# Will this change to a Trainium2 kernel pass its check?

The kernel runs 3 model parts in a row (whispe, codegen350, persimmon) on the 8 cores of one Trainium2 chip. It is written with Tile and Bass and kept as a source tree under src/, which a build step joins into one file. The check builds it, runs it in the instruction-level simulator with the race detector on, and compares the outputs with a reference. The source before the change passes.

## The change

~~~diff
--- a/src/codegen350/attention.py
+++ b/src/codegen350/attention.py
@@ -5,7 +5,7 @@
 def attention(env, st, pool, b):
     a, nc = env.arena, env.nc
     rings = (Ring(a, [f"c.{n}{i}" for i in range(2)]) for n in ("p", "pt"))
-    pipe = Pipeline(env, pool, Banks(a, (0, 1), "c_s"), Banks(a, (2,), "c_t"), *rings, ("act", "dve"))
+    pipe = Pipeline(env, pool, Banks(a, (0, 1), "c_s"), Banks(a, (2,), "c_t"), *rings)
     both = a.bank(3, [P, 2, P], F32, "c_m")
     units = []
     for qt in (2 * b + 1, 2 * b):
--- a/src/codegen350/mlp.py
+++ b/src/codegen350/mlp.py
@@ -1,5 +1,5 @@
 from src.common.arena import Banks
-from src.common.env import ACT, ALU, BF16, P, RANKS
+from src.common.env import ACT, BF16, P, RANKS
 from src.common.mlp import Partial, hidden, total
 from src.codegen350 import config as C
 def _cols(b):
@@ -19,10 +19,13 @@
         st, x = self.st, self.env.exchange
         yield from self.sum.add([(st.w_o[:, 0, :], st.mix[:, _cols(self.b)])], False, True)
         x.scatter(x.inbox.parts[self.b][:], self.part[:].rearrange("p s f -> p (s f)"))
-def finish(env, st, b, bank):
+def finish(env, st, y0, b, bank):
+    own = slice(b * C.BLOCK, (b + 1) * C.BLOCK)
     ps, sums = env.arena.norm_bank(bank, "c_sum")
-    total(env, ps.rearrange("p k i -> p (k i)"), env.exchange.inbox.parts[b], env.consts.ident)
-    env.nc.vector.tensor_tensor(st.y1[:, :, b * C.BLOCK : (b + 1) * C.BLOCK], ps, st.resid[:, b, :, :], op=ALU.add)
+    total(env, ps, env.exchange.inbox.parts[b][:].rearrange("p r (k i) -> p r k i", i=C.BLOCK), env.consts.ident, [y0[:, :, own]])
+    for ct in range(C.KT):
+        env.bias.onto_features("c.b_down", ps[:, ct, :], ct, True)
+    env.nc.vector.tensor_copy(st.y1[:, :, own], ps)
     return sums
 def rows_out(env, st, bank):
     nc, y1 = env.nc, env.exchange.inbox.y1
--- a/src/codegen350/norm_in.py
+++ b/src/codegen350/norm_in.py
@@ -1,9 +1,7 @@
-from src.common.env import ALU, P
 from src.common.norms import norm_columns
 from src.codegen350 import config as C
 def norm_in(env, st, pool, y0, b, sums):
     x = y0[:, :, b * C.BLOCK : (b + 1) * C.BLOCK]
     yield from norm_columns(env, pool, sums, st.h_own[:, b, :, :], x, x, C.EPS)
     env.exchange.gather(env.exchange.inbox.h[b][:].rearrange("p r k i -> p r (k i)"), st.h_own[:, b, :, :].rearrange("p k i -> p (k i)"))
-    env.nc.gpsimd.tensor_tensor(st.resid[:, b, :, :], x, st.cols.col("b_down").unsqueeze(2).broadcast_to([P, C.KT, C.BLOCK]), op=ALU.add)
 
--- a/src/codegen350/setup.py
+++ b/src/codegen350/setup.py
@@ -9,7 +9,8 @@
     st = State()
     w = lambda n: env.ins["codegen350_" + n]
     sec = env.stream.section("codegen_small")
-    st.rows, st.spans = load_rows(const, sec, {k: w(k) for k in ("g_a", "b_a", "b_up", "b_down")}, "c", None)
+    st.rows, st.spans = load_rows(const, sec, {k: w(k) for k in ("g_a", "b_a", "b_up")}, "c", None)
+    env.bias.add_load(sec, "c.b_down", w("b_down"), None)
     st.tables = {}
     for n in ("cos", "sin"):
         st.tables[n] = const.tile([P, C.TT, C.ROTATED // 2], BF16, name=f"{n}_rows")
@@ -22,9 +23,9 @@
     st.w_kqv = env.arena.place("c.w_kqv", [P, C.KT, 3 * P], BF16)
     src = lambda n: w(n).rearrange("(t p) n -> p t n", p=P)
     sec.group(st.w_kqv, [(st.w_kqv[:, :, n * P : (n + 1) * P], src(f"w_{x}")) for n, x in enumerate("kqv")])
-    for n in ("w_up", "w_o", "w_down"):
-        setattr(st, n, sec.weight(f"c.{n}", w(n)))
-    sec.issue(depth=4)
+    for n, pieces in (("w_up", 4), ("w_o", 1), ("w_down", 4)):
+        setattr(st, n, sec.weight(f"c.{n}", w(n), pieces))
+    sec.issue(depth=3)
 def turn(env, st, const, pool):
     nc = env.nc
     st.cols = turn_rows(env, const, env.arena.bank(7, [P, 128], BF16, "cols"), st.rows, st.spans, "c")
@@ -56,7 +57,6 @@
 def place(env, st):
     a = env.arena
     st.h_own = a.place("c.h_own", [P, C.BLOCKS, C.KT, C.BLOCK], BF16)
-    st.resid = a.place("c.resid", [P, C.BLOCKS, C.KT, C.BLOCK], F32)
     st.q, st.k, st.mix = (a.place(f"c.{n}", [P, C.TOKENS], BF16) for n in ("q", "k", "mix"))
     st.v = a.place("c.v", [P, C.TT, P], BF16)
     st.hid = a.place("c.hid", [P, C.HT, C.TOKENS], BF16)
--- a/src/common/arena.py
+++ b/src/common/arena.py
@@ -13,11 +13,11 @@
 _W2 = _row(_end(_W1), ("c.w_kqv", 6144), ("c.w_o", 2048), ("c.w_up", 8192), ("c.w_down", 8192))
 _W3 = _row(_end(_W2), ("p.w_up", 32768), ("p.w_down", 32768))
 _HID = _row(0, *[(f"w.hid{b}", 2048) for b in BLOCKS])
-_P_ACT = _row(_W1["w.w_o"][0], ("p.hid", 4096), ("p.resid", 2048), ("p.xn_own", 512), ("p.twice", 1024))
+_P_ACT = _row(_W1["w.w_o"][0], ("p.hid", 4096), ("p.xn_own", 512), ("p.twice", 1024))
 _IN = _row(_end(_W3), *[(f"in.mix{b}", 512) for b in BLOCKS], *[(f"in.h{b}", 4096) for b in BLOCKS], *[(f"in.parts{b}", 4096) for b in BLOCKS], ("in.cols", 1024))
 _FRONT = _row(_end(_IN), *[(f"w.x{t}", 2048) for t in range(6)], ("w.q", 1536), ("w.k", 1536), ("w.v", 1536), ("w.h", 12288))
 _SOFT = _row(_end(_IN), *[(f"w.p{i}", 1536) for i in BLOCKS], *[(f"w.pt{i}", 1536) for i in BLOCKS])
-_C_ACT = _row(_end(_IN), ("c.h_own", 1024), ("c.resid", 2048), ("c.q", 1024), ("c.k", 1024), ("c.v", 1024), ("c.mix", 1024), ("c.hid", 4096),
+_C_ACT = _row(_end(_IN), ("c.h_own", 1024), ("c.q", 1024), ("c.k", 1024), ("c.v", 1024), ("c.mix", 1024), ("c.hid", 4096),
               *[(f"c.p{i}", 1024) for i in range(2)], *[(f"c.pt{i}", 1024) for i in range(2)], ("c.y1", 1024))
 _PART = _row(_FRONT["w.h"][0], ("part0", 4096), ("part1", 4096), ("w.rows", 2048), ("c.rows", 2048))
 _BACK = _row(_end(_FRONT), *[(f"w.mix{b}", 512) for b in BLOCKS], ("w.x1", 3072), *[(f"w.h2_own{b}", 512) for b in BLOCKS], ("w.y0", 1536), ("w.own", 2048))
--- a/src/common/env.py
+++ b/src/common/env.py
@@ -8,5 +8,5 @@
         self.tc, self.nc = tc, tc.nc
         self.ins, self.outs = ins, outs
         self.rank = None
-        self.consts = self.arena = self.exchange = self.stream = None
+        self.consts = self.bias = self.arena = self.exchange = self.stream = None
 
--- a/src/common/fold.py
+++ b/src/common/fold.py
@@ -4,9 +4,12 @@
     for t in range(w.shape[2] // P):
         for kt in range(k_tiles):
             env.nc.tensor.matmul(ps[:, t : t + 1], w[:, kt, t * P : (t + 1) * P], bias[:, kt : kt + 1], start=kt == 0, stop=kt == k_tiles - 1)
-def fold_gain(env, w, gain):
+def fold_gain(env, w, gain, engine="dve"):
     for kt in range(w.shape[1]):
-        env.nc.vector.tensor_scalar(w[:, kt, :], w[:, kt, :], gain[:, kt : kt + 1], None, op0=ALU.mult)
+        if engine == "pool":
+            env.nc.gpsimd.tensor_scalar(w[:, kt, :], w[:, kt, :], gain[:, kt : kt + 1], 1.0, op0=ALU.mult, op1=ALU.mult)
+        else:
+            env.nc.vector.tensor_scalar(w[:, kt, :], w[:, kt, :], gain[:, kt : kt + 1], None, op0=ALU.mult)
         yield
 def fold_twice(env, w, gain):
     half = w.shape[1] // 2
--- a/src/common/mlp.py
+++ b/src/common/mlp.py
@@ -34,7 +34,8 @@
             nc.scalar.copy(dst, src)
         else:
             nc.vector.tensor_copy(dst, src)
-def total(env, ps, parts, ident):
-    for r in range(8):
-        env.nc.tensor.matmul(ps, ident[:], parts[:, r, :], start=r == 0, stop=r == 7)
+def total(env, ps, parts, ident, more=()):
+    terms = [parts[:, r, :] for r in range(8)] + list(more)
+    for n, term in enumerate(terms):
+        env.nc.tensor.matmul(ps, ident[:], term, start=n == 0, stop=False, skip_group_check=True)
 
--- a/src/common/softmax.py
+++ b/src/common/softmax.py
@@ -6,9 +6,9 @@
         self.e = slice(head * head_dim, (head + 1) * head_dim)
         self.tiles = keys // P
 class Pipeline:
-    def __init__(self, env, pool, scores, turns, p, pt, copies):
+    def __init__(self, env, pool, scores, turns, p, pt):
         self.env, self.pool = env, pool
-        self.scores, self.turns, self.p, self.pt, self.copies, self.n = scores, turns, p, pt, copies, 0
+        self.scores, self.turns, self.p, self.pt = scores, turns, p, pt
     def score(self, u):
         nc, c = self.env.nc, self.env.consts
         u.s = self.scores.take([P, u.keys], F32)
@@ -35,11 +35,7 @@
         for rt in range(u.tiles):
             nc.tensor.transpose(turned[:, rt, :], u.p[:, rt * P : (rt + 1) * P], self.env.consts.ident[:])
         u.pt = self.pt.take([P, u.tiles, P], BF16)
-        self.n += 1
-        if self.copies[self.n % len(self.copies)] == "act":
-            nc.scalar.copy(u.pt[:], turned[:])
-        else:
-            nc.vector.tensor_copy(u.pt[:], turned[:])
+        nc.scalar.copy(u.pt[:], turned[:])
     def mix(self, u):
         for rt in range(u.tiles):
             self.env.nc.tensor.matmul(u.out()[u.e, :], u.v[:, rt, u.e], u.pt[:, rt, :], start=rt == 0, stop=rt == u.tiles - 1)
--- a/src/common/vectors.py
+++ b/src/common/vectors.py
@@ -25,13 +25,17 @@
     env.nc.vector.tensor_copy(tile[:], bank[:, :at])
     env.nc.vector.tensor_copy(exact[:], bank[:, :at])
     return Columns(tile, exact, spans)
-def load_row(pool, section, ap, name, queue):
-    tile = pool.tile([1, ap.shape[0]], BF16, name=name)
-    section.add(tile, tile[:], ap.rearrange("(o n) -> o n", o=1), queue)
-    return tile
-def spread_row(env, pool, ps, row, name):
-    env.nc.tensor.matmul(ps, env.consts.ones[:1, :], row[:], start=True, stop=True)
-    tile = pool.tile([P, row.shape[1]], F32, name=name)
-    env.nc.vector.tensor_copy(tile[:], ps)
-    return tile
+class BiasRows:
+    def __init__(self, env, pool, width):
+        self.env, self.tile, self.at = env, pool.tile([97, width], BF16, name="bias_rows"), {}
+    def add_load(self, section, name, ap, queue):
+        at = self.at[name] = 32 * len(self.at), ap.shape[0]
+        section.group(self.tile, [(self.tile[at[0] : at[0] + 1, : at[1]], ap.rearrange("(o n) -> o n", o=1))], queue)
+    def onto_features(self, name, ps, t, stop):
+        at, _ = self.at[name]
+        ones = self.env.consts.ones[at : at + 1, : ps.shape[1]]
+        self.env.nc.tensor.matmul(ps, self.tile[at : at + 1, t * P : (t + 1) * P], ones, start=False, stop=stop, skip_group_check=True)
+    def onto_tokens(self, name, ps, stop):
+        at, n = self.at[name]
+        self.env.nc.tensor.matmul(ps, self.env.consts.ones[at : at + 1, :], self.tile[at : at + 1, :n], start=False, stop=stop, skip_group_check=True)
 
--- a/src/persimmon/finish.py
+++ b/src/persimmon/finish.py
@@ -1,24 +1,20 @@
-from src.common.env import ALU, BF16, F32, P, RANKS
+from src.common.env import F32, P, RANKS
 from src.common.mlp import total
 from src.persimmon import config as C
 def send_residual(env, st, y1):
     for half in range(2):
         env.nc.gpsimd.tensor_copy(st.twice[:, half, :, :], y1)
     env.exchange.scatter(env.exchange.inbox.cols[:].rearrange("p r k i -> p r (k i)"), st.twice[:].rearrange("p h k i -> p (h k i)"))
-def residual(env, st, bank):
-    nc = env.nc
-    nc.gpsimd.tensor_copy(st.x_flat[:].rearrange("p k (r i) -> p k r i", i=C.BLOCK), env.exchange.inbox.cols[:].rearrange("p r k i -> p k r i"))
-    ps = env.arena.bank(bank, [P, C.TT, 2, P], BF16, "p_res")
-    for tt in range(C.TT):
-        for k in range(2):
-            nc.tensor.transpose(ps[:, tt, k, :], st.x_flat[:, k, tt * P : (tt + 1) * P], env.consts.ident[:])
-    bias = st.b_down[:].unsqueeze(1).broadcast_to([P, C.TT, C.COLS])
-    nc.vector.tensor_tensor(st.resid[:], ps[:].rearrange("p t k q -> p t (k q)"), bias, op=ALU.add)
+def take_residual(env, st):
+    env.nc.gpsimd.tensor_copy(st.x_flat[:].rearrange("p k (r i) -> p k r i", i=C.BLOCK), env.exchange.inbox.cols[:].rearrange("p r k i -> p k r i"))
 def finish(env, st, tt, bank):
     nc, box = env.nc, env.exchange.inbox
     ps = env.arena.bank(bank, [P, C.COLS], F32, "p_sum")
     total(env, ps[:], box.parts[1 + tt], env.consts.ident)
-    nc.vector.tensor_tensor(st.y2[:, tt, :], ps[:], st.resid[:, tt, :], op=ALU.add)
+    env.bias.onto_tokens("p.b_down", ps[:], False)
+    for k in range(2):
+        nc.tensor.matmul(ps[:, k * P : (k + 1) * P], st.x_flat[:, k, tt * P : (tt + 1) * P], env.consts.ident[:], start=False, stop=k == 1, skip_group_check=True)
+    nc.vector.tensor_copy(st.y2[:, tt, :], ps[:])
     whole = box.h[tt][:].rearrange("p r k i -> p r (k i)")
     out = env.outs[2][tt * P : (tt + 1) * P, :].rearrange("p (r c) -> p r c", r=RANKS)
     env.exchange.to_zero(box.h[tt][:], lambda r: whole[:, r, :], st.y2[:, tt, :], lambda: nc.sync.dma_start(out, whole))
--- a/src/persimmon/setup.py
+++ b/src/persimmon/setup.py
@@ -1,6 +1,6 @@
 from src.common.env import ALU, BF16, F32, P
 from src.common.fold import fold_bias, fold_twice
-from src.common.vectors import load_row, load_rows, spread_row, turn_rows
+from src.common.vectors import load_rows, turn_rows
 from src.persimmon import config as C
 class State:
     pass
@@ -9,18 +9,17 @@
     w = lambda n: env.ins["persimmon_" + n]
     sec = env.stream.section("persimmon_small")
     st.rows, st.spans = load_rows(const, sec, {k: w(k) for k in ("g_m", "b_m", "b_up")}, "p", None)
-    st.b_down_row = load_row(const, sec, w("b_down"), "p_b_down_row", None)
+    env.bias.add_load(sec, "p.b_down", w("b_down"), None)
     sec.issue()
     return st
 def load(env, st):
     w = lambda n: env.ins["persimmon_" + n]
     sec = env.stream.section("persimmon")
     for n in ("w_up", "w_down"):
-        setattr(st, n, sec.weight(f"p.{n}", w(n), 8))
-    sec.issue(depth=3)
+        setattr(st, n, sec.weight(f"p.{n}", w(n), 16 if n == "w_up" else 8))
+    sec.issue(depth=2)
 def turn(env, st, const):
     st.cols = turn_rows(env, const, env.arena.bank(7, [P, 128], BF16, "cols"), st.rows, st.spans, "p")
-    st.b_down = spread_row(env, const, env.arena.bank(7, [P, C.COLS], F32, "spread")[:], st.b_down_row, "p_b_down")
 def fold(env, st, const):
     ps = env.arena.bank(7, [P, C.HT], F32, "fold")
     fold_bias(env, ps, st.w_up, st.cols.exact("b_m"))
@@ -31,7 +30,6 @@
 def place(env, st):
     a = env.arena
     st.hid = a.place("p.hid", [P, C.HT, C.TOKENS], BF16)
-    st.resid = a.place("p.resid", [P, C.TT, C.COLS], F32)
     st.xn_own = a.place("p.xn_own", [P, C.KH, C.BLOCK], BF16)
     st.twice = a.place("p.twice", [P, 2, C.KH, C.BLOCK], BF16)
     st.x_flat = a.place("p.x_flat", [P, 2, C.TOKENS], BF16)
--- a/src/schedule.py
+++ b/src/schedule.py
@@ -7,6 +7,7 @@
 from src.common.exchange import Exchange
 from src.common.order import chain, drain, play, weave
 from src.common.stream import Stream
+from src.common.vectors import BiasRows
 from src.persimmon import finish as p_finish
 from src.persimmon import mlp as p_mlp
 from src.persimmon import norm_in as p_norm
@@ -18,7 +19,7 @@
 from src.whispe import qkv as w_qkv
 from src.whispe import setup as w_setup
 def run(env, stack, const, pool):
-    env.stream = Stream(env)
+    env.stream, env.bias = Stream(env), BiasRows(env, const, 1024)
     w, c, p = w_setup.load(env, const), c_setup.load_small(env, const), p_setup.load_small(env, const)
     c_setup.load(env, c)
     p_setup.load(env, p)
@@ -31,38 +32,54 @@
         whispe_attention(env, const, pool, w, att)
         whispe_mlp(env, const, pool, w, c, p)
         codegen(env, const, pool, w, c, p)
-        persimmon(env, p, c)
+        persimmon(env, w, c, p)
 def part(env, n):
     return env.arena.place(f"part{n % 2}", [P, RANKS, 256], BF16)
 def whispe_front(env, const, pool, w):
-    norm, project = w_norm.NormIn(env, w, pool), w_qkv.Project(env, w)
-    for tt in range(3):
+    norm, project, warm = w_norm.NormIn(env, w, pool), w_qkv.Project(env, w), env.consts.warm
+    w_setup.turn_gains(env, w, const)
+    norm.moments(0)
+    norm.normalize(0)
+    norm.moments(1)
+    norm.normalize(1)
+    for tt in (2, 3, 4):
         norm.moments(tt)
-    for third in range(3):
-        norm.turn(third)
-        if third == 0:
-            w_setup.turn(env, w, const)
-        norm.affine(third)
-        for tt in range(2 * third + 3, min(6, 2 * third + 5)):
-            norm.moments(tt)
-        project.turned("k", third)
-        if third < 2:
-            project.turned("q", third)
-            project.values(third)
+    norm.turn(0, 2)
+    warm(env, 2)
+    norm.affine(0)
+    w_setup.turn(env, w, const)
+    norm.normalize(2)
+    norm.normalize(3)
+    norm.moments(5)
+    project.turned("k", 0)
+    project.turned("q", 0)
+    project.values(0)
+    norm.turn(1, 2)
+    norm.affine(1)
+    norm.normalize(4)
+    norm.normalize(5)
+    project.turned("k", 1)
+    project.turned("q", 1)
+    project.values(1)
+    norm.turn(2, 2)
+    warm(env, 3)
+    norm.affine(2)
+    project.turned("k", 2)
     att = w_attention.attention(env, w, pool, (1, 0, 2))
     play(att)
     project.values(2)
     project.turned("q", 2)
-    w_merge.turn_input(env, w)
     return att
 def whispe_attention(env, const, pool, w, att):
     fold = w_setup.fold(env, w, const)
-    play((att, 2), fold, att, (fold, 2), att, (fold, 2), att, (fold, 2), att, (fold, 2), att)
+    play((att, 2), fold)
+    for _ in range(5):
+        play(att, fold)
     merge = w_merge.merge(env, w, pool, 1)
-    play(att, merge, att, merge, att, merge, (att, 2))
+    play(att, fold, merge, att, merge, att, merge, (att, 2))
     merge = w_merge.merge(env, w, pool, 0)
-    play(merge, att, merge, att, merge)
-    drain(att)
+    play(fold, merge, att, merge, att, merge)
+    drain(att, fold)
 def whispe_mlp(env, const, pool, w, c, p):
     weave(chain(w_mlp.up(env, w, 1), w_mlp.down(env, w, 1, part(env, 0))), w_merge.merge(env, w, pool, 2), first=1)
     c_setup.turn(env, c, const, pool)
@@ -92,7 +109,7 @@
     weave(c_attention.attention(env, c, pool, 1), down[1].mlp())
     drain(down[1].attention())
     weave(w_mlp.down(env, w, 2, part(env, 0)), fold)
-    sums = c_mlp.finish(env, c, 1, 7)
+    sums = c_mlp.finish(env, c, w.y0, 1, 7)
     p_setup.place(env, p)
     y1 = c.y1[:, :, 32:64]
     weave(p_norm.norm_in(env, p, pool, y1, sums), project.queries(0))
@@ -104,10 +121,10 @@
     weave(p_mlp.up(env, p), att)
     w_mlp.rows_out(env, w, 0)
     drain(down[0].mlp(), down[0].attention())
-def persimmon(env, p, c):
-    p_finish.residual(env, p, 6)
+def persimmon(env, w, c, p):
+    p_finish.take_residual(env, p)
     drain(p_mlp.down(env, p, 0))
-    c_mlp.finish(env, c, 0, 6)
+    c_mlp.finish(env, c, w.y0, 0, 6)
     c_mlp.rows_out(env, c, 7)
     drain(p_mlp.down(env, p, 1))
     p_finish.finish(env, p, 0, 2)
--- a/src/whispe/attention.py
+++ b/src/whispe/attention.py
@@ -5,7 +5,7 @@
 def attention(env, st, pool, blocks):
     a, nc = env.arena, env.nc
     rings = (Ring(a, [f"w.{n}{i}" for i in range(3)]) for n in ("p", "pt"))
-    pipe = Pipeline(env, pool, Banks(a, (0, 2), "w_s"), Banks(a, (4, 5), "w_t"), *rings, ("act", "dve", "act"))
+    pipe = Pipeline(env, pool, Banks(a, (0, 2), "w_s"), Banks(a, (4, 5), "w_t"), *rings)
     units, banks = [], {}
     for b in blocks:
         for qt in (2 * b, 2 * b + 1):
@@ -22,5 +22,5 @@
             nc.vector.tensor_scalar(out, src, st.cols.col("b_v"), None, op0=ALU.add)
             if first:
                 env.exchange.scatter(env.exchange.inbox.mix[b][:], st.mix[b][:].rearrange("p s i -> p (s i)"))
-    return pipe.run(units, after, {-1: 4, 0: 5, 1: 2, 2: 2, 3: 1, 4: 1})
+    return pipe.run(units, after, {-1: 3, 0: 5, 1: 2, 2: 2, **{i: 1 for i in range(3, 12)}})
 
--- a/src/whispe/merge.py
+++ b/src/whispe/merge.py
@@ -1,23 +1,19 @@
-from src.common.env import ALU, BF16, P
+from src.common.env import BF16, P
 from src.common.norms import norm_columns
 from src.whispe import config as C
-def turn_input(env, st):
-    nc = env.nc
-    ps = env.arena.bank(7, [P, C.KT, C.OWN], BF16, "own")
-    for kt in range(C.KT):
-        nc.tensor.transpose(ps[:, kt, :], st.own[:, kt * P : (kt + 1) * P], env.consts.ident[: C.OWN, : C.OWN])
-    nc.vector.tensor_tensor(st.x1[:], ps[:], st.cols.col("b_o").unsqueeze(2).broadcast_to([P, C.KT, C.OWN]), op=ALU.add)
 def merge(env, st, pool, b):
     nc, box = env.nc, env.exchange.inbox
     own = slice(b * C.BLOCK, (b + 1) * C.BLOCK)
     y, sums = env.arena.norm_bank(7, "w_y")
     for ct in range(C.KT):
+        cols = slice(ct * P, (ct + 1) * P)
+        nc.tensor.matmul(y[:, ct, :], st.own[:, cols], env.consts.ident[: C.OWN, own], start=True, stop=False, skip_group_check=True)
+        env.bias.onto_features("w.b_o", y[:, ct, :], ct, False)
         for r in range(C.KT):
-            nc.tensor.matmul(y[:, ct, :], st.w_o[:, r, ct * P : (ct + 1) * P], box.mix[b][:, r, :], start=r == 0, stop=r == C.KT - 1)
+            nc.tensor.matmul(y[:, ct, :], st.w_o[:, r, cols], box.mix[b][:, r, :], start=False, stop=r == C.KT - 1, skip_group_check=True)
     near = pool.tile([P, C.KT, C.BLOCK], BF16, name="x1_near")
-    nc.vector.tensor_tensor(near[:], y, st.x1[:, :, own], op=ALU.add)
-    nc.vector.tensor_tensor(st.x1[:, :, own], y, st.x1[:, :, own], op=ALU.add)
+    nc.vector.tensor_copy(near[:], y)
+    nc.scalar.copy(st.x1[:, :, own], y)
     yield from norm_columns(env, pool, sums, st.h2_own[b][:], st.x1[:, :, own], near[:], C.EPS)
     env.exchange.gather(box.h[b][:].rearrange("p r k i -> p r (k i)"), st.h2_own[b][:].rearrange("p k i -> p (k i)"))
-    nc.gpsimd.tensor_tensor(st.x1[:, :, own], st.x1[:, :, own], st.cols.col("b_down").unsqueeze(2).broadcast_to([P, C.KT, C.BLOCK]), op=ALU.add)
 
--- a/src/whispe/mlp.py
+++ b/src/whispe/mlp.py
@@ -14,6 +14,8 @@
     own = slice(b * C.BLOCK, (b + 1) * C.BLOCK)
     ps, sums = env.arena.norm_bank(bank, "w_sum")
     total(env, ps.rearrange("p k i -> p (k i)"), env.exchange.inbox.parts[b], env.consts.ident)
+    for ct in range(C.KT):
+        env.bias.onto_features("w.b_down", ps[:, ct, :], ct, True)
     env.nc.vector.tensor_tensor(st.y0[:, :, own], ps, st.x1[:, :, own], op=ALU.add)
     return sums
 def rows_out(env, st, bank):
--- a/src/whispe/norm_in.py
+++ b/src/whispe/norm_in.py
@@ -12,18 +12,20 @@
         self.shift = pool.tile([P, C.TT], F32, name="shift", bufs=1)
     def moments(self, tt):
         env, nc, one = self.env, self.env.nc, slice(tt, tt + 1)
-        x = self.st.x[tt]
-        row_moments(env, self.pool, self.mv[:, tt, :], x[:])
+        row_moments(env, self.pool, self.mv[:, tt, :], self.st.x[tt][:])
         rsqrt_pool(env, self.rstd[:, one], self.mv[:, tt, 1:2], C.EPS, env.consts.minus_half[:, :1])
         nc.gpsimd.tensor_scalar(self.shift[:, one], self.mv[:, tt, 0:1], self.rstd[:, one], -1.0, op0=ALU.mult, op1=ALU.mult)
+    def normalize(self, tt):
+        nc, one, x = self.env.nc, slice(tt, tt + 1), self.st.x[tt]
         if tt % 2:
             nc.gpsimd.tensor_scalar(x[:], x[:], self.rstd[:, one], self.shift[:, one], op0=ALU.mult, op1=ALU.add)
         else:
             nc.scalar.activation(x[:], x[:], ACT.Identity, bias=self.shift[:, one], scale=self.rstd[:, one])
-    def turn(self, third):
+    def turn(self, third, warm=0):
         env, nc = self.env, self.env.nc
         self.turned = [self.banks.take([P, C.KT // 2, C.SPAN], BF16) for _ in range(2)]
         for j in range(2):
+            env.consts.warm(env, warm)
             wide = self.st.x[2 * third + j][:].rearrange("p (q t) -> p t q", t=C.KT)
             for kt in range(C.KT):
                 nc.tensor.transpose(self.turned[kt % 2][:, kt // 2, j * P : (j + 1) * P], wide[:, kt, :], env.consts.ident[:])
--- a/src/whispe/setup.py
+++ b/src/whispe/setup.py
@@ -20,7 +20,9 @@
         t = a.place(f"w.{n}", [P, C.KT, P], BF16)
         sec.add(t, t[:], w(n).rearrange("(p t) n -> p t n", t=C.KT))
         setattr(st, n, t)
-    st.rows, st.spans = load_rows(const, sec, {k: w(k) for k in ("b_q", "b_k", "b_v", "g_m", "b_m", "b_up", "b_o", "b_down")}, "w", None)
+    st.rows, st.spans = load_rows(const, sec, {k: w(k) for k in ("b_q", "b_k", "b_v", "g_m", "b_m", "b_up")}, "w", nc.scalar)
+    for n in ("b_o", "b_down"):
+        env.bias.add_load(sec, f"w.{n}", w(n), None)
     st.own = a.place("w.own", [C.OWN, C.DIM], BF16)
     own = [bass.ds(env.rank * C.BLOCK + b * C.BLOCK * RANKS, C.BLOCK) for b in range(C.BLOCKS)]
     sec.group(st.own, [(st.own[b * C.BLOCK : (b + 1) * C.BLOCK, :], w("x")[own[b], :]) for b in range(C.BLOCKS)])
@@ -45,12 +47,13 @@
     st.b_up = const.tile([P, C.HT], F32, name="w_b_up")
     env.nc.vector.tensor_tensor(st.b_up[:], ps[:], st.cols.col("b_up"), op=ALU.add)
     yield
-    yield from fold_gain(env, st.w_up, st.cols.col("g_m"))
-def turn(env, st, const):
-    st.cols = turn_rows(env, const, env.arena.bank(7, [P, 128], BF16, "cols"), st.rows, st.spans, "w")
+    yield from fold_gain(env, st.w_up, st.cols.col("g_m"), "pool")
+def turn_gains(env, st, const):
     st.gain, st.bias = (const.tile([P, C.KT], F32, name=f"w_{n}_a32") for n in ("g", "b"))
     env.nc.vector.tensor_copy(st.gain[:], st.g_a[:])
     env.nc.vector.tensor_copy(st.bias[:], st.b_a[:])
+def turn(env, st, const):
+    st.cols = turn_rows(env, const, env.arena.bank(7, [P, 128], BF16, "cols"), st.rows, st.spans, "w")
     st.b_q = const.tile([P, 1], F32, name="w_b_q")
     env.nc.vector.tensor_scalar(st.b_q[:], st.cols.col("b_q"), C.SCALE, None, op0=ALU.mult)
 
~~~

## Review

The change drops residual tiles and adds bias rows through matmul on the tensor engine. The list of the files of src/ should show where the arena, streams, constants and schedule are set.

~~~text
$ wc -l src/*
    1 src/NAME
  206 src/build.py
   17 src/codegen350/attention.py
   14 src/codegen350/config.py
   35 src/codegen350/mlp.py
    8 src/codegen350/norm_in.py
   41 src/codegen350/qkv.py
   63 src/codegen350/setup.py
   54 src/common/arena.py
   31 src/common/consts.py
   11 src/common/env.py
   47 src/common/exchange.py
   17 src/common/fold.py
   39 src/common/mlp.py
   33 src/common/norms.py
   28 src/common/order.py
   24 src/common/rsqrt.py
   61 src/common/softmax.py
   52 src/common/stream.py
   36 src/common/vectors.py
   19 src/main.py
   12 src/persimmon/config.py
   24 src/persimmon/finish.py
   26 src/persimmon/mlp.py
    5 src/persimmon/norm_in.py
   38 src/persimmon/setup.py
  114 src/schedule.py
   25 src/whispe/attention.py
   16 src/whispe/config.py
   22 src/whispe/merge.py
   27 src/whispe/mlp.py
   34 src/whispe/norm_in.py
   26 src/whispe/qkv.py
   55 src/whispe/setup.py
 1261 total
~~~

The list showed 34 files, with src/common/arena.py of 54 lines as the memory map. Which byte ranges do c.resid, p.resid, w.y0, w.own, w.x1 and the inbox tiles occupy?

~~~text
$ cat -n src/common/arena.py | sed -n '1,54p'
1	from concourse import mybir
2	BANK, FLOAT32 = 2048, mybir.dt.float32
3	BLOCKS = range(3)
4	def _row(base, *items):
5	    out = {}
6	    for name, size in items:
7	        out[name] = (base, size)
8	        base += size
9	    return out
10	def _end(row):
11	    return max(a + n for a, n in row.values())
12	_W1 = _row(0, ("w.w_k", 2048), ("w.w_q", 2048), ("w.w_v", 2048), ("w.w_o", 16384), ("w.w_up", 8192), ("w.w_down", 8192))
13	_W2 = _row(_end(_W1), ("c.w_kqv", 6144), ("c.w_o", 2048), ("c.w_up", 8192), ("c.w_down", 8192))
14	_W3 = _row(_end(_W2), ("p.w_up", 32768), ("p.w_down", 32768))
15	_HID = _row(0, *[(f"w.hid{b}", 2048) for b in BLOCKS])
16	_P_ACT = _row(_W1["w.w_o"][0], ("p.hid", 4096), ("p.resid", 2048), ("p.xn_own", 512), ("p.twice", 1024))
17	_IN = _row(_end(_W3), *[(f"in.mix{b}", 512) for b in BLOCKS], *[(f"in.h{b}", 4096) for b in BLOCKS], *[(f"in.parts{b}", 4096) for b in BLOCKS], ("in.cols", 1024))
18	_FRONT = _row(_end(_IN), *[(f"w.x{t}", 2048) for t in range(6)], ("w.q", 1536), ("w.k", 1536), ("w.v", 1536), ("w.h", 12288))
19	_SOFT = _row(_end(_IN), *[(f"w.p{i}", 1536) for i in BLOCKS], *[(f"w.pt{i}", 1536) for i in BLOCKS])
20	_C_ACT = _row(_end(_IN), ("c.h_own", 1024), ("c.resid", 2048), ("c.q", 1024), ("c.k", 1024), ("c.v", 1024), ("c.mix", 1024), ("c.hid", 4096),
21	              *[(f"c.p{i}", 1024) for i in range(2)], *[(f"c.pt{i}", 1024) for i in range(2)], ("c.y1", 1024))
22	_PART = _row(_FRONT["w.h"][0], ("part0", 4096), ("part1", 4096), ("w.rows", 2048), ("c.rows", 2048))
23	_BACK = _row(_end(_FRONT), *[(f"w.mix{b}", 512) for b in BLOCKS], ("w.x1", 3072), *[(f"w.h2_own{b}", 512) for b in BLOCKS], ("w.y0", 1536), ("w.own", 2048))
24	_P_BACK = _row(_end(_FRONT), ("p.x_flat", 1024), ("p.y2", 1024), ("p.pos0", 1024), ("p.pos1", 1024))
25	PLAN = {**_W1, **_W2, **_W3, **_HID, **_P_ACT, **_IN, **_FRONT, **_SOFT, **_C_ACT, **_PART, **_BACK, **_P_BACK}
26	class Arena:
27	    def __init__(self, env, stack):
28	        self.sbuf = stack.enter_context(env.tc.tile_pool(name="arena", bufs=1))
29	        self.psum = stack.enter_context(env.tc.psum_pool(name="banks", bufs=1))
30	    def place(self, name, shape, dtype):
31	        at, size = PLAN[name]
32	        n = {"bfloat16": 2, "float32": 4}[dtype.name]
33	        for d in shape[1:]:
34	            n *= d
35	        assert n <= size, (name, n, size)
36	        return self.sbuf.tile(list(shape), dtype, name=name.replace(".", "_"), offset=at)
37	    def bank(self, first, shape, dtype, name):
38	        return self.psum.tile(list(shape), dtype, name=name, tag=f"bank{first}_{name}", offset=first * BANK)
39	    def norm_bank(self, first, name):
40	        both = self.bank(first, [128, 320], FLOAT32, name)
41	        return both[:, :256].rearrange("p (k i) -> p k i", k=8), both[:, 256:].rearrange("p (j i) -> p j i", j=2)
42	class Banks:
43	    def __init__(self, arena, firsts, name):
44	        self.arena, self.firsts, self.name, self.n = arena, firsts, name, 0
45	    def take(self, shape, dtype):
46	        first = self.firsts[self.n % len(self.firsts)]
47	        self.n += 1
48	        return self.arena.bank(first, shape, dtype, self.name)
49	class Ring:
50	    def __init__(self, arena, names):
51	        self.arena, self.names, self.n = arena, names, 0
52	    def take(self, shape, dtype):
53	        self.n += 1
54	        return self.arena.place(self.names[(self.n - 1) % len(self.names)], shape, dtype)
~~~

The file list named src/common/consts.py with 31 lines; the change calls env.consts.warm and slices env.consts.ones at rows up to 96. Does consts.py define warm, and what shape is ones?

~~~text
$ cat -n src/common/consts.py | sed -n '1,31p'
1	from concourse.masks import make_causal_mask, make_identity
2	from src.common.env import ALU, BF16, F32, P
3	MASKED = -1e30
4	class Consts:
5	    def __init__(self, env, pool):
6	        nc = env.nc
7	        self.ident = pool.tile([P, P], BF16, name="ident")
8	        make_identity(nc, self.ident[:])
9	        self.mask = pool.tile([P, P], BF16, name="causal")
10	        make_causal_mask(nc, self.mask[:], mask_val=MASKED)
11	        self.ones = pool.tile([P, P], BF16, name="ones")
12	        nc.vector.memset(self.ones[:], 1.0)
13	        self.zeros = pool.tile([P, 512], BF16, name="zeros")
14	        nc.vector.memset(self.zeros[:], 0.0)
15	        self.minus_half = pool.tile([P, 4], F32, name="minus_half")
16	        nc.vector.memset(self.minus_half[:], -0.5)
17	    def warm(self, env, n, bank=7):
18	        ps = env.arena.bank(bank, [P, 512], F32, "warm") if n else None
19	        for _ in range(n):
20	            env.nc.tensor.matmul(ps[:], self.zeros[:, :P], self.zeros[:], start=True, stop=True)
21	def make_pair_swap(env, pool, ident, heads, head_dim, rotated):
22	    nc = env.nc
23	    swap = pool.tile([P, P], BF16, name="pair_swap")
24	    nc.vector.memset(swap[:], 0.0)
25	    for h in range(heads):
26	        span = slice(h * head_dim, h * head_dim + rotated)
27	        src = ident[:, span].rearrange("p (j two) -> p j two", two=2)
28	        dst = swap[:, span].rearrange("p (j two) -> p j two", two=2)
29	        nc.vector.tensor_copy(dst[:, :, 1], src[:, :, 0])
30	        nc.vector.tensor_scalar(dst[:, :, 0], src[:, :, 1], -1.0, None, op0=ALU.mult)
31	    return swap
~~~

The file list named src/schedule.py with 114 lines, which the change reorders. In which order do the phases place and use tiles and banks before the change?

~~~text
$ cat -n src/schedule.py | sed -n '18,97p'
18	from src.whispe import qkv as w_qkv
19	from src.whispe import setup as w_setup
20	def run(env, stack, const, pool):
21	    env.stream = Stream(env)
22	    w, c, p = w_setup.load(env, const), c_setup.load_small(env, const), p_setup.load_small(env, const)
23	    c_setup.load(env, c)
24	    p_setup.load(env, p)
25	    env.exchange = Exchange(env, stack, 24)
26	    w_setup.place(env, w)
27	    with env.tc.manual_schedule():
28	        env.consts.warm(env, 26)
29	        att = whispe_front(env, const, pool, w)
30	        w_setup.place_hidden(env, w)
31	        whispe_attention(env, const, pool, w, att)
32	        whispe_mlp(env, const, pool, w, c, p)
33	        codegen(env, const, pool, w, c, p)
34	        persimmon(env, p, c)
35	def part(env, n):
36	    return env.arena.place(f"part{n % 2}", [P, RANKS, 256], BF16)
37	def whispe_front(env, const, pool, w):
38	    norm, project = w_norm.NormIn(env, w, pool), w_qkv.Project(env, w)
39	    for tt in range(3):
40	        norm.moments(tt)
41	    for third in range(3):
42	        norm.turn(third)
43	        if third == 0:
44	            w_setup.turn(env, w, const)
45	        norm.affine(third)
46	        for tt in range(2 * third + 3, min(6, 2 * third + 5)):
47	            norm.moments(tt)
48	        project.turned("k", third)
49	        if third < 2:
50	            project.turned("q", third)
51	            project.values(third)
52	    att = w_attention.attention(env, w, pool, (1, 0, 2))
53	    play(att)
54	    project.values(2)
55	    project.turned("q", 2)
56	    w_merge.turn_input(env, w)
57	    return att
58	def whispe_attention(env, const, pool, w, att):
59	    fold = w_setup.fold(env, w, const)
60	    play((att, 2), fold, att, (fold, 2), att, (fold, 2), att, (fold, 2), att, (fold, 2), att)
61	    merge = w_merge.merge(env, w, pool, 1)
62	    play(att, merge, att, merge, att, merge, (att, 2))
63	    merge = w_merge.merge(env, w, pool, 0)
64	    play(merge, att, merge, att, merge)
65	    drain(att)
66	def whispe_mlp(env, const, pool, w, c, p):
67	    weave(chain(w_mlp.up(env, w, 1), w_mlp.down(env, w, 1, part(env, 0))), w_merge.merge(env, w, pool, 2), first=1)
68	    c_setup.turn(env, c, const, pool)
69	    c_setup.place(env, c)
70	    fold = c_setup.fold(env, c, const)
71	    play(fold)
72	    weave(w_mlp.up(env, w, 0), chain(fold))
73	    norm = codegen_norm(env, pool, w, c, 1, 6)
74	    play((norm, 2))
75	    weave(w_mlp.down(env, w, 0, part(env, 1)), norm)
76	    p_setup.turn(env, p, const)
77	    weave(w_mlp.up(env, w, 2), fold)
78	    drain(fold)
79	def codegen_norm(env, pool, w, c, b, bank):
80	    sums = w_mlp.finish(env, w, b, bank)
81	    yield
82	    yield from c_norm.norm_in(env, c, pool, w.y0, b, sums)
83	def codegen(env, const, pool, w, c, p):
84	    project = c_qkv.Project(env, c, pool)
85	    fold = p_setup.fold(env, p, const)
86	    norm = codegen_norm(env, pool, w, c, 0, 7)
87	    play((norm, 2))
88	    weave(chain(project.run(1), project.queries(1)), norm)
89	    weave(c_mlp.up(env, c, 1), fold)
90	    drain(project.run(0))
91	    down = [c_mlp.Down(env, c, b, part(env, b)) for b in (0, 1)]
92	    weave(c_attention.attention(env, c, pool, 1), down[1].mlp())
93	    drain(down[1].attention())
94	    weave(w_mlp.down(env, w, 2, part(env, 0)), fold)
95	    sums = c_mlp.finish(env, c, 1, 7)
96	    p_setup.place(env, p)
97	    y1 = c.y1[:, :, 32:64]
~~~

Do the docs describe tile_critical with done, or the start flag of an accumulation group?

~~~text
$ grep -rnE 'tile_critical|done=|skip_group_check|zero region|accumulation group|start=True|base partition|partition 96' docs
(library or docs, not printed)
~~~

The docs grep pointed to 02-tile.md lines 118 to 160 for sections with done, and to 02-psum.md lines 105 to 162: a start clears has_written bits over the bank and quadrants written. How does the simulator treat a start per column group, and a group left without stop as in persimmon finish?

~~~text
$ cat -n docs/trainium-docs/memories/02-psum.md | sed -n '120,180p'
(library or docs, not printed)
~~~

In softmax.py, how does Pipeline.run use the counts dictionary, and how many yields does each unit give?

~~~text
$ cat -n src/common/softmax.py | sed -n '1,61p'
1	from src.common.env import ACT, ALU, AXIS, BF16, F32, P
2	CHUNK = 512
3	class Unit:
4	    def __init__(self, q, k, v, head, head_dim, qt, keys, causal, out):
5	        self.q, self.k, self.v, self.qt, self.keys, self.causal, self.out = q, k, v, qt, keys, causal, out
6	        self.e = slice(head * head_dim, (head + 1) * head_dim)
7	        self.tiles = keys // P
8	class Pipeline:
9	    def __init__(self, env, pool, scores, turns, p, pt, copies):
10	        self.env, self.pool = env, pool
11	        self.scores, self.turns, self.p, self.pt, self.copies, self.n = scores, turns, p, pt, copies, 0
12	    def score(self, u):
13	        nc, c = self.env.nc, self.env.consts
14	        u.s = self.scores.take([P, u.keys], F32)
15	        for a in range(0, u.keys, CHUNK):
16	            z = min(u.keys, a + CHUNK)
17	            last = u.causal and z == u.keys
18	            nc.tensor.matmul(u.s[:, a:z], u.q[u.e, u.qt * P : (u.qt + 1) * P], u.k[u.e, a:z], start=True, stop=not last, skip_group_check=u.causal)
19	        if u.causal:
20	            nc.tensor.matmul(u.s[:, u.keys - P :], c.ident[:], c.mask[:], start=False, stop=True, skip_group_check=True)
21	    def exp(self, u):
22	        nc = self.env.nc
23	        low, total, inv = (self.pool.tile([P, 1], F32, name=f"sm_{n}", bufs=3) for n in ("low", "sum", "inv"))
24	        nc.vector.reduce_max(low[:], u.s[:], axis=AXIS.X, negate=True)
25	        u.p = self.p.take([P, u.keys], BF16)
26	        nc.scalar.activation(u.p[:], u.s[:], ACT.Exp, bias=low[:], accum_out=total[:])
27	        u.total, u.inv = total, inv
28	    def divide(self, u):
29	        nc = self.env.nc
30	        nc.vector.reciprocal(u.inv[:], u.total[:])
31	        nc.vector.tensor_scalar(u.p[:], u.p[:], u.inv[:], None, op0=ALU.mult)
32	    def turn(self, u):
33	        nc = self.env.nc
34	        turned = self.turns.take([P, u.tiles, P], BF16)
35	        for rt in range(u.tiles):
36	            nc.tensor.transpose(turned[:, rt, :], u.p[:, rt * P : (rt + 1) * P], self.env.consts.ident[:])
37	        u.pt = self.pt.take([P, u.tiles, P], BF16)
38	        self.n += 1
39	        if self.copies[self.n % len(self.copies)] == "act":
40	            nc.scalar.copy(u.pt[:], turned[:])
41	        else:
42	            nc.vector.tensor_copy(u.pt[:], turned[:])
43	    def mix(self, u):
44	        for rt in range(u.tiles):
45	            self.env.nc.tensor.matmul(u.out()[u.e, :], u.v[:, rt, u.e], u.pt[:, rt, :], start=rt == 0, stop=rt == u.tiles - 1)
46	    def run(self, units, after, warm=None):
47	        n = len(units)
48	        for i in range(-2, n + 1):
49	            if i + 2 < n:
50	                self.score(units[i + 2])
51	            self.env.consts.warm(self.env, (warm or {}).get(i, 0))
52	            if 0 <= i + 1 < n:
53	                self.exp(units[i + 1])
54	            if 0 <= i < n:
55	                self.divide(units[i])
56	            if 0 <= i - 1:
57	                self.mix(units[i - 1])
58	                after(units[i - 1])
59	            if 0 <= i < n:
60	                self.turn(units[i])
61	            yield i
~~~

Another hazard is y0 being changed before codegen finish reads it, or sums matmuls meeting the skipped groups. In common/norms.py, does norm_columns write its x argument, and with which start flags are sums written?

~~~text
$ cat -n src/common/norms.py | sed -n '1,33p'
1	from src.common.env import ACT, ALU, BF16, F32, P
2	from src.common.rsqrt import rsqrt
3	CHUNK = 512
4	def row_moments(env, pool, mv, x):
5	    nc = env.nc
6	    rows, cols = x.shape
7	    n = cols // CHUNK
8	    stats = pool.tile([rows, n, nc.vector.BN_STATS_DIM], F32, name="ln_stats")
9	    for c in range(n):
10	        nc.vector.bn_stats(stats[:, c, :], x[:, c * CHUNK : (c + 1) * CHUNK])
11	    nc.vector.bn_aggr(mv, stats[:])
12	def affine_columns(env, out, turned, gain, bias, engine):
13	    if engine == "act":
14	        env.nc.scalar.activation(out, turned, ACT.Identity, bias=bias, scale=gain)
15	    else:
16	        env.nc.vector.tensor_scalar(out, turned, gain, bias, op0=ALU.mult, op1=ALU.add)
17	def norm_columns(env, pool, sums, out, x, x_bf16, eps):
18	    nc = env.nc
19	    _, tiles, n = x.shape
20	    dim = tiles * P
21	    wide = [P, tiles, n]
22	    for t in range(tiles):
23	        nc.tensor.matmul(sums[:, 0, :], env.consts.ones[:], x_bf16[:, t, :], start=t == 0, stop=t == tiles - 1)
24	    yield
25	    c = pool.tile(wide, F32, name="lc_c")
26	    nc.vector.scalar_tensor_tensor(c[:], sums[:, 0, :].unsqueeze(1).broadcast_to(wide), -1.0 / dim, x, op0=ALU.mult, op1=ALU.add)
27	    sq = pool.tile(wide, BF16, name="lc_sq")
28	    nc.scalar.activation(sq[:], c[:], ACT.Square)
29	    for t in range(tiles):
30	        nc.tensor.matmul(sums[:, 1, :], env.consts.ones[:], sq[:, t, :], start=t == 0, stop=t == tiles - 1)
31	    yield
32	    h = rsqrt(env, pool, sums[:, 1, :], 1.0 / dim, eps)
33	    nc.vector.scalar_tensor_tensor(out, c[:], -2.0, h[:].unsqueeze(1).broadcast_to(wide), op0=ALU.mult, op1=ALU.mult)
~~~

Skipped matmuls open no group. But run warms bank 7 at steps 7 and 8 between the yields of merge(1), whose sums lie in bank 7. How does Tile treat overlapping tiles given by offset?

~~~text
$ grep -rnE 'offset=|released tile|after (its|the) release|use.{0,20}after.{0,20}release|overlapping (tile|slot)' docs/trainium-docs/programming-models/02-tile.md
(library or docs, not printed)
~~~

The step index of each warm in the merge is decisive. In whispe/attention.py, how many units are built, and is the counts dictionary passed so that steps 7, 8 and 11 call warm on bank 7?

~~~text
$ cat -n src/whispe/attention.py | sed -n '1,25p'
1	from src.common.arena import Banks, Ring
2	from src.common.env import ALU, F32, P
3	from src.common.softmax import Pipeline, Unit
4	from src.whispe import config as C
5	def attention(env, st, pool, blocks):
6	    a, nc = env.arena, env.nc
7	    rings = (Ring(a, [f"w.{n}{i}" for i in range(3)]) for n in ("p", "pt"))
8	    pipe = Pipeline(env, pool, Banks(a, (0, 2), "w_s"), Banks(a, (4, 5), "w_t"), *rings, ("act", "dve", "act"))
9	    units, banks = [], {}
10	    for b in blocks:
11	        for qt in (2 * b, 2 * b + 1):
12	            for h in range(C.HEADS_HERE):
13	                units.append(Unit(st.q, st.k, st.v, h, C.HEAD_DIM, qt, C.TOKENS, False, lambda qt=qt: mixed(qt)))
14	    def mixed(qt):
15	        if qt not in banks:
16	            banks[qt] = a.bank(6, [P, P], F32, "w_m")
17	        return banks[qt]
18	    def after(u):
19	        if u.e.start:
20	            b, first = u.qt // 2, u.qt % 2 * 4
21	            out, src = st.mix[b][:, first : first + 4, :], mixed(u.qt)[:].rearrange("p (s i) -> p s i", s=4)
22	            nc.vector.tensor_scalar(out, src, st.cols.col("b_v"), None, op0=ALU.add)
23	            if first:
24	                env.exchange.scatter(env.exchange.inbox.mix[b][:], st.mix[b][:].rearrange("p s i -> p (s i)"))
25	    return pipe.run(units, after, {-1: 4, 0: 5, 1: 2, 2: 2, 3: 1, 4: 1})
~~~

The grep pointed to 02-tile.md line 48: the first write of a tile waits for the last use of tiles written earlier there. What do lines 44 to 72 say when the earlier tile is read again afterwards?

~~~text
$ cat -n docs/trainium-docs/programming-models/02-tile.md | sed -n '44,72p'
(library or docs, not printed)
~~~

The attention file shows no head count, and the step count depends on C.HEADS_HERE. In whispe/config.py, what is HEADS_HERE, to give the number of units and the steps that exist?

~~~text
$ cat -n src/whispe/config.py | sed -n '1,16p'
1	ALL = ("core_a", "core_b", "hbm")
2	TOKENS, DIM, HEADS, HEAD_DIM, HIDDEN = 768, 1024, 16, 64, 4096
3	EPS, SCALE = 1e-5, 0.125
4	HEADS_HERE = 2
5	BLOCK, BLOCKS = 32, 3
6	SPAN = 256
7	OWN = BLOCK * BLOCKS
8	KT = DIM // 128
9	HT = HIDDEN // 8 // 128
10	TT = TOKENS // 128
11	HALF = TOKENS // 2
12	SHARDS = {
13	    "whispe_w_q": (None, ALL), "whispe_w_k": (None, ALL), "whispe_w_v": (None, ALL),
14	    "whispe_b_q": (ALL,), "whispe_b_k": (ALL,), "whispe_b_v": (ALL,),
15	    "whispe_w_up": (None, ALL), "whispe_b_up": (ALL,), "whispe_w_down": (ALL, None),
16	}
~~~

The lines of whispe/config.py gave HEADS_HERE 2, so the attention has 3*2*2=12 units and steps -2 to 12. 02-tile.md line 48 says that a first write waits for the last use of earlier tiles on its bytes. Still open: does the check accept the warm tile placed in bank 7 between two steps of merge(1)?

## Verdict

1. The change extends the whispe warm dictionary from keys up to 4 to every step 3 to 11; Consts.warm (consts.py 17-20) writes 512 F32 columns of bank 7, 2048 bytes, a whole bank.
2. Steps run from -2 (softmax.py 48). The front plays -2; whispe_attention plays -1 and 0, then 1 to 5, then 6, fold, merge(1), 7, merge, 8, merge. The 12 units make 7, 8 and 11 exist.
3. merge takes w_y in bank 7; norm_columns writes sums 0, yields, reads sums 0 and writes sums 1, yields, reads sums 1 (norms.py 22-32). Before, the last warm was step 4, ahead of merge.
4. Now step 7 writes the warm tile between sums 0 and sums 1. It waits for the last use of w_y (02-tile.md 48), the read of sums 1, whose matmul stands behind warm on the tensor engine. Neither can go: a cycle, likely refused by the build. Step 11 does the same in merge(0).
5. Closed: w.y0 starts 6144 into _BACK, beyond the 4096 bytes of _P_BACK; skipped matmuls open no group (02-psum.md 169).

Forecast: deadlock.

## The check

~~~text
tile_stack_whispe_codegen350_persimmon.py: 32 modules, 1107 lines
E   concourse.bass_interp.DeadlockException: Deadlock detected!
E   Tile warm_1004 (needed by I-1005, InstMatmult from src/common/consts.py:20) is waiting for a slot of tag 'bank7_warm' of pool 'banks' (bufs=1); live tiles on the bytes of that tag's free slots: w_y_909.
E   If tiles on the same bytes must be live at the same time, give one of them other bytes, for example with offset= or a larger ring window.
Core 0 deadlocked waiting for tile slot warm_1004 (space=PSUM, bytes=262144, tag=Some("bank7_warm_banks_105")) in I-1005
(cores stuck: [0]; every core's waits and its program are in check.log)
1 failed
~~~

## Finding the cause

The build answered that it refuses the warm tile: Tile warm_1004 waits for a slot of bank7_warm, and the live tile there is w_y_909. This patch takes the warm matmuls out of the steps that fall inside a merge. Does the kernel build and pass once steps 7, 8 and 11 no longer warm bank 7?

The message names warm_1004, written by the matmul of src/common/consts.py:20, waiting for bank 7 while w_y_909 is live there. The new dictionary in src/whispe/attention.py warms at each step 3 to 11. whispe_attention plays step 6, the fold, the first part of merge(1), step 7, its second part, step 8, its third part; merge(0) likewise encloses steps 11 and 12. The first part takes w_y in bank 7, the second writes sums 1 there, and the third reads sums 1. A warm at step 7 must wait for that last read, while the matmul of sums 1 comes after warm on the tensor engine. Before the change, step 4 was the last to warm. Steps 3 to 6, 9 and 10 lie outside a merge.

~~~diff
--- a/src/whispe/attention.py
+++ b/src/whispe/attention.py
@@ -22,5 +22,5 @@
             nc.vector.tensor_scalar(out, src, st.cols.col("b_v"), None, op0=ALU.add)
             if first:
                 env.exchange.scatter(env.exchange.inbox.mix[b][:], st.mix[b][:].rearrange("p s i -> p (s i)"))
-    return pipe.run(units, after, {-1: 3, 0: 5, 1: 2, 2: 2, **{i: 1 for i in range(3, 12)}})
+    return pipe.run(units, after, {-1: 3, 0: 5, 1: 2, 2: 2, **{i: 1 for i in (3, 4, 5, 6, 9, 10)}})
 
~~~

The build should no longer stop at bank7_warm, since each remaining warm tile stands before or after a whole merge. The kernel then likely runs on the 8 cores and matches the reference. The additional warm matmuls at steps 5, 6, 9 and 10 stay.

~~~text
tile_stack_whispe_codegen350_persimmon.py: 32 modules, 1107 lines
Relative error of output 0 in the simulator: 3.471e-03
Relative error of output 1 in the simulator: 5.088e-03
Relative error of output 2 in the simulator: 5.969e-03
1 passed
~~~

## Why

The change extended the warm steps in src/whispe/attention.py from 4 up to 11. Step 7 then falls between the first and second parts of merge(1), step 8 between its second and third, and step 11 between the first and second parts of merge(0). At step 7 the warm tile in bank 7 waits for the last read of w_y, the read of sums 1, while the matmul that writes sums 1 stands behind warm on the tensor engine. Tile's scheduler stopped the build with warm_1004 waiting while w_y_909 was live. Taking out steps 7, 8 and 11 together made the check pass. In these runs attention warms between the parts of a merge failed, and with each of them before or after a whole merge the kernel passed.

Read before the verdict: src/common/arena.py:1-54, src/common/consts.py:1-31, src/schedule.py:18-97, docs/trainium-docs/memories/02-psum.md:120-180, src/common/softmax.py:1-61, src/common/norms.py:1-33, src/whispe/attention.py:1-25, docs/trainium-docs/programming-models/02-tile.md:44-72, src/whispe/config.py:1-16.
